# Will this change to a Trainium2 kernel pass its check?

The kernel runs 3 model parts in a row (pythia1b, helium, granmoe) on the 8 cores of one Trainium2 chip. It is written with Tile and Bass and kept as a source tree under src/, which a build step joins into one file. The check builds it, runs it in the instruction-level simulator with the race detector on, and compares the outputs with a reference. The source before the change passes.

## The change

~~~diff
--- a/src/granmoe/plan.py
+++ b/src/granmoe/plan.py
@@ -11,7 +11,7 @@
         self.angles = a("hid", 1024, "g_angles", [P, 2, 32], BF, (0, 2))
         self.w_o = a("mlp", 36864, "g_w_o", [P, 2, 1024], BF, (7, 9))
         self.keys = [a("hm", 3072 * j, f"g_keys{j}", [P, 24, 64], BF, (7, 8)) for j in range(3)]
-        self.v = [a("att", 5376 + 3072 * j, f"g_v{j}", [P, 24, 64], BF, (5, 9)) for j in range(3)]
+        self.v = [a("early", 40960 + 3072 * j, f"g_v{j}", [P, 24, 64], BF, (8, 9)) for j in range(3)]
         self.kt = a("early", 0, "g_kt", [P, PAIRS, KEYS], BF, (8, 9))
         self.y1 = a("early", 14336, "g_y1", [P, K, ROWS], BF, (9, 10))
         self.sq = a("early", 14720, "g_sq", [P, K, ROWS], BF, (9, 9))
--- a/src/helium/plan.py
+++ b/src/helium/plan.py
@@ -14,8 +14,7 @@
         self.h = [a("part", 6144 + 3072 * j, f"h{j}", [P, 8, ROWS], BF, (7, 7)) for j in range(2)]
         self.hid = [a("hid", 384 * f, f"h_hid{f}", [P, ROWS], BF, (7, 8)) for f in range(len(FF))]
         self.part = a("part", 6144, "h_part", [P, 16, ROWS], BF, (8, 9))
-        self.recv = a("early", 8192, "h_recv", [P, 8, 2, ROWS], BF, (9, 10))
-        self.recv_dram = k.nc.dram_tensor("h_recv_dram", [P, 8, 2, ROWS], BF)
+        self.recv = a("att", 5376, "h_recv", [P, 8, 2, ROWS], BF, (5, 10))
         self.last = a("small", 11520, "last_part", [P, 8, 24], BF, (8, 9))
         self.last_recv = a("small", 0, "last_recv", [P, 8, 8, 24], BF, (0, 9))
         self.own = [a("small", 7680 + 384 * j, f"h_own{j}", [P, ROWS], BF, (9, 10)) for j in range(2)]
--- a/src/schedule.py
+++ b/src/schedule.py
@@ -16,8 +16,8 @@
     k = Kernel(tc, ins, outs)
     setup.place(k)
     k.py, k.he, k.gr = PythiaPlan(k), HeliumPlan(k), GranmoePlan(k)
-    targets = [*k.py.recv[LATE], *k.py.recv[EARLY], *k.py.y, k.he.last_recv, k.gr.recv, k.he.all_rows, k.py.all_rows[EARLY]]
-    drams = [k.he.recv_dram[:, :, :, :], k.py.all_rows[LATE][:, :, :, :]]
+    targets = [*k.py.recv[LATE], *k.py.recv[EARLY], *k.py.y, k.he.last_recv, k.he.recv, k.gr.recv, k.he.all_rows, k.py.all_rows[EARLY]]
+    drams = [k.py.all_rows[LATE][:, :, :, :]]
     with tc.manual_schedule():
         k.x = Exchange(k, [t[:] for t in targets] + drams, 14)
         first_rows(k)
@@ -87,15 +87,15 @@
         k.stream.run(s, helium_load.down(k))
         k.stream.run(s, granmoe_load.cache(k, "k"))
         k.stream.run(s, granmoe_load.projections(k))
+    with Section(k) as s:
         k.stream.run(s, granmoe_load.cache(k, "v"))
         k.stream.run(s, granmoe_load.output(k))
-    with Section(k) as s:
         helium_down.tiles(k, s, range(8))
     k.x.send(k.he.last_recv[:], k.he.last[:], repeat="R p d t -> S p R d t")
     with Section(k) as s:
         helium_down.tiles(k, s, range(8, 16))
         output.zeros(k, s)
-    k.x.send(k.he.recv_dram[:, :, :, :], k.he.part[:], rearrange="R p (S a) t -> S p R a t")
+    k.x.send(k.he.recv[:], k.he.part[:], rearrange="R p (S a) t -> S p R a t")
 def granmoe(k):
     p = k.py
     k.x.send_home(p.all_rows[LATE][:, :, :, :], p.rows[LATE][:])
@@ -103,8 +103,6 @@
         down.tiles(k, s, EARLY, EVEN)
     k.x.scatter_parts(p.recv[EARLY][0][:], p.part[EARLY][0][:])
     with Section(k) as s:
-        mark = k.stream.load(s, k.he.recv, k.he.recv[:], k.he.recv_dram[:, :, :, :])
-        s.frees(mark, k.he.recv_dram)
         keys.pairs(k, s, range(12))
         down.tiles(k, s, EARLY, ODD[:3])
         h, squared = granmoe_norm.rows(k, s)
~~~

## Review

The diff moves g_v to early 40960, puts h_recv in SBUF at att 5376, and moves the v and output loads into a later Section. What order of sections, sends and loads does src/schedule.py set ahead of the helium and granmoe hunks?

~~~text
$ cat -n src/schedule.py | sed -n '1,80p'
1	from src.common import rows, setup
2	from src.common.exchange import Exchange
3	from src.common.kernel import Kernel
4	from src.common.names import ACT
5	from src.common.order import Section, wait
6	from src.granmoe import keys, load as granmoe_load, mix as granmoe_mix, norm as granmoe_norm, output, project as granmoe_project
7	from src.granmoe import rotation, scores as granmoe_scores
8	from src.granmoe.plan import Plan as GranmoePlan
9	from src.helium import down as helium_down, fold as helium_fold, gate, load as helium_load, norm as helium_norm
10	from src.helium.plan import Plan as HeliumPlan
11	from src.pythia1b import down, fold, load, mix, norm, project, scores, tables, up
12	from src.pythia1b.config import EARLY, LATE
13	from src.pythia1b.plan import Plan as PythiaPlan
14	EVEN, ODD = range(0, 16, 2), range(1, 16, 2)
15	def run(tc, ins, outs):
16	    k = Kernel(tc, ins, outs)
17	    setup.place(k)
18	    k.py, k.he, k.gr = PythiaPlan(k), HeliumPlan(k), GranmoePlan(k)
19	    targets = [*k.py.recv[LATE], *k.py.recv[EARLY], *k.py.y, k.he.last_recv, k.gr.recv, k.he.all_rows, k.py.all_rows[EARLY]]
20	    drams = [k.he.recv_dram[:, :, :, :], k.py.all_rows[LATE][:, :, :, :]]
21	    with tc.manual_schedule():
22	        k.x = Exchange(k, [t[:] for t in targets] + drams, 14)
23	        first_rows(k)
24	        attention_and_late_rows(k)
25	        late_exchange(k)
26	        helium(k)
27	        granmoe(k)
28	        ends(k)
29	        k.x.close()
30	    k.arena.close()
31	def first_rows(k):
32	    weights = load.weights(k)
33	    setup.early(k)
34	    with Section(k) as s:
35	        load.rows(k, s)
36	        k.stream.batch(s, k.small[0], k.vectors[0].loads(), k.nc.scalar)
37	        k.stream.batch(s, k.small[1], k.vectors[1].loads() + load.angles(k) + granmoe_load.angles(k), k.nc.sync)
38	        k.stream.run(s, weights)
39	        norm.emit(k, s)
40	    load.residual(k)
41	    project.emit(k)
42	    rotation.emit(k)
43	def attention_and_late_rows(k):
44	    p = k.py
45	    with Section(k) as s:
46	        k.stream.run(s, helium_load.gate_up(k, 0))
47	        scores.emit(k, s)
48	        up.tiles(k, s, LATE, (0, 1, 2))
49	        mix.turn(k, s, LATE)
50	        up.tiles(k, s, LATE, (3,))
51	        mix.values(k, s, LATE)
52	        up.tiles(k, s, LATE, (4,))
53	        mix.turn(k, s, EARLY)
54	        up.tiles(k, s, LATE, (5,))
55	        mix.values(k, s, EARLY)
56	        up.tiles(k, s, LATE, (6, 7))
57	        s.frees(k.mark["scores"], p.q, p.k)
58	    with Section(k) as s:
59	        tables.residual(k, s)
60	    for j, which in enumerate((EVEN, ODD)):
61	        with Section(k) as s:
62	            down.tiles(k, s, LATE, which)
63	        k.x.scatter_parts(p.recv[LATE][j][:], p.part[LATE][j][:])
64	def late_exchange(k):
65	    p = k.py
66	    with Section(k) as s:
67	        up.tiles(k, s, EARLY, (0, 1, 2))
68	        fold.tile(k, s, LATE, 0)
69	    k.x.gather_tiles(p.y[0][:], p.own[LATE][0][:])
70	    with Section(k) as s:
71	        fold.tile(k, s, LATE, 1)
72	    k.x.gather_tiles(p.y[1][:], p.own[LATE][1][:])
73	    with Section(k) as s:
74	        up.tiles(k, s, EARLY, (3, 4))
75	        wait(k.nc.sync, k.mark["hid", EARLY, 4])
76	        k.stream.run(s, helium_load.gate_up(k, 1))
77	        up.tiles(k, s, EARLY, (5, 6, 7))
78	        rows.turn(k, s, p.own[LATE], p.rows[LATE])
79	        k.nc.scalar.preload_act_table(ACT.Sqrt)
80	def helium(k):
~~~

Lines 15 to 29 give the phases, and 64 to 79 the one before the hunk. How do helium, granmoe and ends use h_recv and the v load?

~~~text
$ cat -n src/schedule.py | sed -n '80,150p'
80	def helium(k):
81	    with Section(k) as s:
82	        gains = helium_norm.gains(k, s)
83	        gate.emit(k, s, gains, helium_norm.squares(k, s), range(4))
84	    with Section(k) as s:
85	        gate.emit(k, s, None, None, range(4, 7))
86	        keys.pad(k, s)
87	        k.stream.run(s, helium_load.down(k))
88	        k.stream.run(s, granmoe_load.cache(k, "k"))
89	        k.stream.run(s, granmoe_load.projections(k))
90	        k.stream.run(s, granmoe_load.cache(k, "v"))
91	        k.stream.run(s, granmoe_load.output(k))
92	    with Section(k) as s:
93	        helium_down.tiles(k, s, range(8))
94	    k.x.send(k.he.last_recv[:], k.he.last[:], repeat="R p d t -> S p R d t")
95	    with Section(k) as s:
96	        helium_down.tiles(k, s, range(8, 16))
97	        output.zeros(k, s)
98	    k.x.send(k.he.recv_dram[:, :, :, :], k.he.part[:], rearrange="R p (S a) t -> S p R a t")
99	def granmoe(k):
100	    p = k.py
101	    k.x.send_home(p.all_rows[LATE][:, :, :, :], p.rows[LATE][:])
102	    with Section(k) as s:
103	        down.tiles(k, s, EARLY, EVEN)
104	    k.x.scatter_parts(p.recv[EARLY][0][:], p.part[EARLY][0][:])
105	    with Section(k) as s:
106	        mark = k.stream.load(s, k.he.recv, k.he.recv[:], k.he.recv_dram[:, :, :, :])
107	        s.frees(mark, k.he.recv_dram)
108	        keys.pairs(k, s, range(12))
109	        down.tiles(k, s, EARLY, ODD[:3])
110	        h, squared = granmoe_norm.rows(k, s)
111	        down.tiles(k, s, EARLY, ODD[3:4])
112	        root = granmoe_norm.root(k, s, squared)
113	        there = granmoe_project.emit(k, s, h, root)
114	        down.tiles(k, s, EARLY, ODD[4:5])
115	        new = granmoe_project.turn(k, s, there)
116	        down.tiles(k, s, EARLY, ODD[5:6])
117	        there = granmoe_scores.emit(k, s)
118	        down.tiles(k, s, EARLY, ODD[6:8])
119	    k.x.scatter_parts(p.recv[EARLY][1][:], p.part[EARLY][1][:])
120	    with Section(k) as s:
121	        there = granmoe_mix.turn(k, s, there)
122	        there = granmoe_mix.values(k, s, there, new)
123	        output.project(k, s, there)
124	    k.x.send(k.gr.recv[:], k.gr.part[:], repeat="R p n -> S p R n")
125	    with Section(k) as s:
126	        marks = [helium_fold.tile(k, s, j) for j in range(2)]
127	        rows.turn(k, s, k.he.own, k.he.rows, *marks)
128	    k.x.send_home(k.he.all_rows[:], k.he.rows[:])
129	    rows.store(k, p.rows[LATE], p.all_rows[LATE][:, :, :, :], k.outs[0], 192)
130	def ends(k):
131	    p = k.py
132	    with Section(k) as s:
133	        fold.tile(k, s, EARLY, 0)
134	    with Section(k) as s:
135	        there = fold.tile(k, s, EARLY, 1)
136	        rows.turn(k, s, p.own[EARLY], p.rows[EARLY], there)
137	    k.x.send_home(p.all_rows[EARLY][:], p.rows[EARLY][:])
138	    with Section(k) as s:
139	        output.finish(k, s)
140	    k.nc.scalar.dma_start(out=k.outs[2][:, :], in_=k.gr.rows[:])
141	    rows.store(k, k.he.rows, k.he.all_rows[:], k.outs[1], 0)
142	    rows.store(k, p.rows[EARLY], p.all_rows[EARLY][:], k.outs[0], 0)
~~~

The plan hunks place tiles by region name, offset and phases such as (5, 10), and no line read so far shows who else lies there. Which tiles in src/ are placed in att and early, and at which offsets and phases?

~~~text
$ grep -rnE '"(att|early)"|def (place|a)\b|arena' src
src/schedule.py:30:    k.arena.close()
src/common/arena.py:8:    "early": 61440,
src/common/arena.py:10:    "att": 14592,
src/common/arena.py:19:        self.guard = nc.sbuf_tensor("arena", [128, sum(REGIONS.values())], mybir.dt.uint8)
src/common/arena.py:28:    def place(self, region, at, name, shape, dtype, phases):
src/common/setup.py:4:def place(k):
src/common/setup.py:5:    place = k.arena.place
src/common/vectors.py:8:        place = k.arena.place
src/common/kernel.py:2:from src.common.arena import Arena
src/common/kernel.py:9:        self.arena = Arena(tc.nc)
src/pythia1b/plan.py:5:        a = k.arena.place
src/pythia1b/plan.py:6:        self.w_k = a("early", 0, "w_k", [P, K, 256], BF, (0, 2))
src/pythia1b/plan.py:7:        self.w_q = a("early", 8192, "w_q", [P, K, 256], BF, (0, 2))
src/pythia1b/plan.py:8:        self.w_v = a("early", 16384, "w_v", [P, K, 256], BF, (0, 2))
src/pythia1b/plan.py:9:        self.x = [a("early", 24576 + 4096 * i, f"x{i}", [P, 2048], BF, (0, 1)) for i in range(3)]
src/pythia1b/plan.py:10:        self.xt = a("early", 36864, "xt", [P, K, ROWS], BF, (1, 2))
src/pythia1b/plan.py:11:        self.ha = a("early", 49152, "ha", [P, K, ROWS], BF, (1, 2))
src/pythia1b/plan.py:16:        self.stats = a("att", 5376, "stats", [P, 3, 4, 6], F32, (1, 1))
src/pythia1b/plan.py:17:        self.mv = a("att", 5664, "mv", [P, 3, 5], F32, (1, 1))
src/pythia1b/plan.py:20:        self.xc = a("att", 0, "xc", [P, 3, 256], BF, (1, 6))
src/pythia1b/plan.py:21:        self.angles = [a("att", 1536 + 384 * i, f"angles{i}", [P, 3, 64], BF, (0, 1)) for i in range(2)]
src/pythia1b/plan.py:22:        self.xct = a("att", 2304, "xct", [P, 2, ROWS], BF, (0, 10))
src/pythia1b/plan.py:23:        self.cos = a("att", 3840, "cos", [64, ROWS], BF, (0, 2))
src/pythia1b/plan.py:24:        self.sin = a("att", 4608, "sin", [64, ROWS], BF, (0, 2))
src/pythia1b/plan.py:25:        self.k = a("att", 5376, "k", [P, 2, ROWS], BF, (2, 4))
src/pythia1b/plan.py:26:        self.q = a("att", 6912, "q", [P, 2, ROWS], BF, (2, 4))
src/pythia1b/plan.py:27:        self.v = a("att", 8448, "v", [P, 3, 256], BF, (2, 4))
src/pythia1b/plan.py:28:        self.turn = a("att", 9984, "turn", [64, 2, ROWS], F32, (2, 2))
src/pythia1b/plan.py:29:        self.p = [a("att", 9984 + 768 * i, f"p{i}", [Q, ROWS], BF, (3, 4)) for i in range(4)]
src/pythia1b/plan.py:30:        self.pt = [a("att", 3840, "pt_early", [P, 2, HALF], BF, (4, 4)), a("att", 13056, "pt_late", [P, 3, HALF], BF, (4, 4))]
src/pythia1b/plan.py:31:        self.mix = [a("att", 1536, "mix_early", [P, 2, HALF], BF, (4, 9)), a("att", 4608, "mix_late", [P, 2, HALF], BF, (4, 5))]
src/pythia1b/plan.py:39:        self.all_rows = [a("early", 32768, "all_rows0", [Q, 8, 2, 256], BF, (9, 10)), k.nc.dram_tensor("all_rows1", [Q, 8, 2, 256], BF)]
src/granmoe/plan.py:5:        a = k.arena.place
src/granmoe/plan.py:14:        self.v = [a("att", 5376 + 3072 * j, f"g_v{j}", [P, 24, 64], BF, (5, 9)) for j in range(3)]
src/granmoe/plan.py:15:        self.kt = a("early", 0, "g_kt", [P, PAIRS, KEYS], BF, (8, 9))
src/granmoe/plan.py:16:        self.y1 = a("early", 14336, "g_y1", [P, K, ROWS], BF, (9, 10))
src/granmoe/plan.py:17:        self.sq = a("early", 14720, "g_sq", [P, K, ROWS], BF, (9, 9))
src/granmoe/plan.py:18:        self.h = a("early", 15104, "g_h", [P, K, ROWS], BF, (9, 9))
src/granmoe/plan.py:19:        self.root = a("early", 15488, "g_root", [P, ROWS], F32, (9, 9))
src/granmoe/plan.py:20:        self.qkv = a("early", 15584, "g_qkv", [P, 2, ROWS], BF, (9, 9))
(58 lines in all)
~~~

Output was 40 of 58 lines, so src/helium/plan.py and the end of the granmoe list are missing. Printed so far, early holds all_rows0 from 32768 and att holds k, q, v and p until phase 4. Which helium tiles lie in early at 40960 to 50176, where three g_v tiles of 24 x 64 x 2 = 3072 bytes go?

~~~text
$ cat -n src/helium/plan.py | sed -n '1,40p'
1	from src.common.names import BF, F32, P
2	from src.helium.config import FF, K, PARTS, ROWS
3	class Plan:
4	    def __init__(self, k):
5	        a = k.arena.place
6	        self.w_gate = [a("early", at, f"w_gate{i}", [P, K, PARTS[i][1]], BF, (3, 7)) for i, at in enumerate((0, 32768))]
7	        self.w_up = [a("early", at, f"h_w_up{i}", [P, K, PARTS[i][1]], BF, (3, 7)) for i, at in enumerate((16384, 44544))]
8	        self.w_down = [a("mlp", 8192 * (1 + i), f"h_w_down{i}", [P, 2, 2048], BF, (7, 8)) for i in range(3)]
9	        self.w_down.append(a("mlp", 32768, "h_w_down3", [P, 1, 2048], BF, (7, 8)))
10	        self.g = [a("early", 56320 + 768 * i, f"g{i}", [P, ROWS], F32, (7, 7)) for i in range(2)]
11	        self.u = [a("early", 57856 + 768 * i, f"u{i}", [P, ROWS], F32, (7, 7)) for i in range(2)]
12	        self.root = a("early", 59392, "root", [P, ROWS], F32, (7, 7))
13	        self.sq = [a("hm", 9216 + 1536 * i, f"sq{i}", [P, 4, ROWS], BF, (7, 7)) for i in range(2)]
14	        self.h = [a("part", 6144 + 3072 * j, f"h{j}", [P, 8, ROWS], BF, (7, 7)) for j in range(2)]
15	        self.hid = [a("hid", 384 * f, f"h_hid{f}", [P, ROWS], BF, (7, 8)) for f in range(len(FF))]
16	        self.part = a("part", 6144, "h_part", [P, 16, ROWS], BF, (8, 9))
17	        self.recv = a("early", 8192, "h_recv", [P, 8, 2, ROWS], BF, (9, 10))
18	        self.recv_dram = k.nc.dram_tensor("h_recv_dram", [P, 8, 2, ROWS], BF)
19	        self.last = a("small", 11520, "last_part", [P, 8, 24], BF, (8, 9))
20	        self.last_recv = a("small", 0, "last_recv", [P, 8, 8, 24], BF, (0, 9))
21	        self.own = [a("small", 7680 + 384 * j, f"h_own{j}", [P, ROWS], BF, (9, 10)) for j in range(2)]
22	        self.rows = a("small", 10496, "h_rows", [96, 2, 256], BF, (9, 10))
23	        self.all_rows = a("early", 24576, "h_all_rows", [96, 8, 2, 256], BF, (9, 10))
~~~

The arena lines 8 and 28 and the phases arguments are unexplained. Does src/common/arena.py refuse overlapping tiles by phase, and what dependency does it make?

~~~text
$ cat -n src/common/arena.py | sed -n '1,60p'
1	from concourse import mybir
2	from src.common.names import BF, F32
3	REGIONS = {
4	    "const": 2816,
5	    "late": 12288,
6	    "small": 12288,
7	    "mlp": 73728,
8	    "early": 61440,
9	    "hm": 12288,
10	    "att": 14592,
11	    "hid": 6144,
12	    "part": 12288,
13	    "tail": 4864,
14	}
15	class Arena:
16	    def __init__(self, nc):
17	        self.nc = nc
18	        self.base, at = (nc.sbuf_base + 31) // 32 * 32, 0
19	        self.guard = nc.sbuf_tensor("arena", [128, sum(REGIONS.values())], mybir.dt.uint8)
20	        self.guard.__enter__()
21	        self.start = {}
22	        for name, size in REGIONS.items():
23	            self.start[name] = at
24	            at += size
25	        self.placed = []
26	    def close(self):
27	        self.guard.__exit__(None, None, None)
28	    def place(self, region, at, name, shape, dtype, phases):
29	        size = {BF: 2, F32: 4}[dtype]
30	        for n in shape[1:]:
31	            size *= n
32	        assert at % 32 == 0 and at + size <= REGIONS[region], (name, at, size, REGIONS[region])
33	        lo = self.start[region] + at
34	        for other, a, b, life in self.placed:
35	            if lo < b and a < lo + size:
36	                assert phases[0] > life[1] or life[0] > phases[1], f"{name} {phases} meets {other} {life}"
37	        self.placed.append((name, lo, lo + size, phases))
38	        return self.nc.alloc_sbuf_tensor_at(name, shape, dtype, offset=self.base + lo)
~~~

The hunk moves k.stream.run of the v cache and of the output weights behind a Section boundary. On which queue and after which waits does src/common/stream.py issue a load?

~~~text
$ cat -n src/common/stream.py | sed -n '1,60p'
1	from src.common.order import Count, wait
2	LANES = 8
3	class Stream:
4	    def __init__(self, k):
5	        self.nc = k.nc
6	        self.lanes = [Count(k.tc, f"lane{i}") for i in range(LANES)]
7	        self.last = [None] * LANES
8	        self.turn = 0
9	    def load(self, s, tensor, dst, src, queue=None):
10	        i = self.turn % LANES
11	        self.turn += 1
12	        queue = queue or self.nc.sync
13	        wait(queue, self.last[i])
14	        self.last[i] = self.lanes[i].up(queue.dma_start(out=dst, in_=src), by=16)
15	        s.frees(self.last[i], tensor)
16	        return self.last[i]
17	    def batch(self, s, count, loads, queue):
18	        for _, dst, src in loads:
19	            mark = count.up(queue.dma_start(out=dst, in_=src), by=16)
20	        s.frees(mark, *(tensor for tensor, _, _ in loads))
21	        return mark
22	    def run(self, s, loads):
23	        for tensor, dst, src in loads:
24	            self.load(s, tensor, dst, src)
~~~

stream.py lines 9 to 16: the wait that src/common/stream.py itself puts before a load is for the earlier mark of one of 8 lanes, so nothing there waits for the gate weights under g_v; arena.py lines 34 to 36 check phases only at build. Hazard one: g_v loads overwriting w_gate1 and h_w_up1 (early 32768 and 44544). What do Section, frees and wait in src/common/order.py order?

~~~text
$ cat -n src/common/order.py | sed -n '1,80p'
1	class Count:
2	    def __init__(self, tc, name):
3	        self.name, self.sem = name, tc.alloc_semaphore(name)
4	        self.n = 0
5	        self.entry = 0
6	        self.seen = {}
7	    def up(self, inst, after=None, by=1):
8	        if after is not None and after[1] > after[0].entry:
9	            inst.wait_op(after[0].sem, after[1] - after[0].entry, "sem-ge")
10	        inst.then_inc(self.sem, by)
11	        self.n += by
12	        return self, self.n
13	def wait(engine, *marks):
14	    for mark in marks:
15	        if mark is None:
16	            continue
17	        count, value = mark
18	        if value > count.entry and value > count.seen.get(engine, 0):
19	            engine.wait_ge(count.sem, value - count.entry)
20	            count.seen[engine] = value
21	class Section:
22	    def __init__(self, k):
23	        self.k, self.done, self.last, self.constants = k, {}, {}, {}
24	    def __enter__(self):
25	        for count in self.k.counts:
26	            count.entry = count.n
27	            count.seen = {}
28	        self.guard = self.k.tc.tile_critical(done=self.done)
29	        self.guard.__enter__()
30	        self.banks = {}
31	        self.k.section = self
32	        return self
33	    def frees(self, mark, *tensors):
34	        count, value = mark
35	        assert value > count.entry, "a mark from before this section"
36	        for t in tensors:
37	            before = self.last.get((t.name, count.name))
38	            self.last[t.name, count.name] = (count, max(value, before[1] if before else 0), t)
39	    def __exit__(self, *exc):
40	        if exc[0] is None:
41	            for bank in self.banks.values():
42	                if bank.free is not None and bank.free[1] > bank.free[0].entry:
43	                    self.frees(bank.free, bank.tensor)
44	            for count, value, t in self.last.values():
45	                self.done.setdefault((count.sem, value - count.entry), []).append(t[:])
46	            for count in self.k.counts:
47	                if count.n > count.entry:
48	                    self.done.setdefault((count.sem, count.n - count.entry), [])
49	            if self.done:
50	                self.done[next(iter(self.done))].extend(t[:] for t in self.constants.values())
51	            self.k.section = None
52	        return self.guard.__exit__(*exc)
~~~

Schedule lines 19 to 22 hand targets and drams to Exchange. Hazard two: peers write h_recv at att 5376 where k, q, v and p0 lie until phase 4; hazard three: readers of h_recv lost the stream mark of line 106. What do send and the other methods wait for, and how is arrival shown?

~~~text
$ cat -n src/common/exchange.py | sed -n '1,80p'
1	from concourse.replica_groups import get_cc_xor_peer_info
2	from src.common.names import CORES, ENG
3	ALL = [list(range(CORES))]
4	ARMS = 128
5	class Exchange:
6	    def __init__(self, k, targets, slots):
7	        self.k = k
8	        self.guard = k.tc.collective(replica_groups=ALL, shared_outs=targets, sems=slots)
9	        self.cc = self.guard.__enter__()
10	        self.slot = 0
11	    def close(self):
12	        self.guard.__exit__(None, None, None)
13	    def send(self, dst, src, **pattern):
14	        sem = self.cc.sems[self.slot]
15	        self.slot += 1
16	        inc = self.cc.remote_dma_broadcast_einops(dst, src, remote_sem=sem, **pattern)
17	        self.cc.wait_inc(sem, inc, acquire=[dst])
18	    def scatter_parts(self, dst, src):
19	        self.send(dst, src, rearrange="R p S t -> S p R t")
20	    def gather_tiles(self, dst, src):
21	        self.send(dst, src, repeat="R p t -> S p R t")
22	    def send_home(self, dst, src):
23	        sem = self.cc.sems[self.slot]
24	        self.slot += 1
25	        for arm in self.k.tc.SwitchCoreId([ENG.Pool], n=ARMS):
26	            rank = arm.logical % CORES
27	            if rank:
28	                peer = get_cc_xor_peer_info(arm.logical, rank)
29	                self.cc.remote_dma(dst[:, rank], src, remote_sem=sem, pid=peer.peer_pid, routing_id=peer.peer_routing_id, dma_engine_mask=peer.peer_dma_mask)
30	            else:
31	                masks = (get_cc_xor_peer_info(arm.logical + r, r).peer_dma_mask for r in range(1, CORES))
32	                self.cc.wait_inc(sem, sum(mask.bit_count() for mask in masks), acquire=[dst])
33	    def at_home(self, engine):
34	        for arm in self.k.tc.SwitchCoreId([engine], n=ARMS):
35	            if arm.logical % CORES == 0:
36	                yield
~~~

The gate tiles under g_v at early are w_gate1 and h_w_up1 by helium plan lines 6 and 7. Which engine reads them in gate.emit, called at schedule lines 83 and 85, and which frees or marks follow?

~~~text
$ cat -n src/helium/gate.py | sed -n '1,60p'
1	from src.common.names import ACT, ALU, P
2	from src.common.order import wait
3	from src.helium.config import FF, K, ROWS
4	def half(k, s, bank, w, f, at, marks=None):
5	    nc, p, n = k.nc, k.he, FF[f]
6	    wait(nc.tensor, bank.free)
7	    order = [2 * r + j for j in range(2) for r in range(8)]
8	    for i, c in enumerate(order):
9	        wait(nc.tensor, marks and marks[i])
10	        inst = nc.tensor.matmul(bank.f[0:n, at:at + ROWS], lhsT=w[f // 4][:, c, f % 4 * P:f % 4 * P + n], rhs=p.h[c % 2][:, c // 2, :], start=i == 0, stop=i == K - 1)
11	    return k.pe.up(inst)
12	def finish(k, s, bank, f, up, root):
13	    nc, p, n = k.nc, k.he, FF[f]
14	    g, u = p.g[f % 2], p.u[f % 2]
15	    wait(nc.vector, up, root, k.mark.get(("g", f % 2)))
16	    a = k.dve.up(nc.vector.tensor_tensor(out=g[0:n], in0=bank.f[0:n, 0:ROWS], in1=p.root[0:n], op=ALU.mult))
17	    wait(nc.scalar, a)
18	    b = k.act.up(nc.scalar.activation(out=g[0:n], in_=g[0:n], func=ACT.Silu))
19	    bank.free = k.dve.up(nc.vector.tensor_tensor(out=u[0:n], in0=bank.f[0:n, ROWS:2 * ROWS], in1=p.root[0:n], op=ALU.mult))
20	    wait(nc.vector, b, bank.free)
21	    there = k.dve.up(nc.vector.tensor_tensor(out=p.hid[f][0:n], in0=g[0:n], in1=u[0:n], op=ALU.mult))
22	    k.mark["g", f % 2] = there
23	    s.frees(there, p.hid[f], g, u, p.root)
24	    s.frees(b, g)
25	def emit(k, s, gains, squares, which):
26	    p = k.he
27	    for f in which:
28	        bank = k.banks.next(s)
29	        half(k, s, bank, p.w_gate, f, 0, gains if f == 0 else None)
30	        if f == 0:
31	            next(squares), next(squares)
32	        up = half(k, s, bank, p.w_up, f, ROWS)
33	        if f == 0:
34	            next(squares), next(squares)
35	            k.mark["root"] = next(squares)
36	        finish(k, s, bank, f, up, k.mark["root"])
37	    s.frees(up, p.w_gate[f // 4], p.w_up[f // 4], *p.h)
~~~

gate.py 10 and 37 put the reads of w_gate1 and h_w_up1 on nc.tensor, with the mark of f = 6 in frees; order.py 45 to 52 passes it to tile_critical's done. exchange.py 17 acquires dst by wait_inc. Which further granmoe tiles lie in early 40960 to 50176 or att 5376 to 11520, so that arena.py 36 would assert?

~~~text
$ cat -n src/granmoe/plan.py | sed -n '1,50p'
1	from src.common.names import BF, F32, P
2	from src.granmoe.config import K, KEYS, PAIRS, ROWS
3	class Plan:
4	    def __init__(self, k):
5	        a = k.arena.place
6	        self.w_q = a("tail", 0, "g_w_q", [P, K, P], BF, (0, 9))
7	        self.w_kv = a("tail", 2048, "g_w_kv", [P, K, P], BF, (0, 9))
8	        self.rot = a("tail", 4096, "g_rot", [P, 3, P], BF, (0, 9))
9	        self.sel = a("hid", 0, "g_sel", [P, 2, P], BF, (0, 2))
10	        self.swp = a("hid", 512, "g_swp", [P, 2, P], BF, (0, 2))
11	        self.angles = a("hid", 1024, "g_angles", [P, 2, 32], BF, (0, 2))
12	        self.w_o = a("mlp", 36864, "g_w_o", [P, 2, 1024], BF, (7, 9))
13	        self.keys = [a("hm", 3072 * j, f"g_keys{j}", [P, 24, 64], BF, (7, 8)) for j in range(3)]
14	        self.v = [a("att", 5376 + 3072 * j, f"g_v{j}", [P, 24, 64], BF, (5, 9)) for j in range(3)]
15	        self.kt = a("early", 0, "g_kt", [P, PAIRS, KEYS], BF, (8, 9))
16	        self.y1 = a("early", 14336, "g_y1", [P, K, ROWS], BF, (9, 10))
17	        self.sq = a("early", 14720, "g_sq", [P, K, ROWS], BF, (9, 9))
18	        self.h = a("early", 15104, "g_h", [P, K, ROWS], BF, (9, 9))
19	        self.root = a("early", 15488, "g_root", [P, ROWS], F32, (9, 9))
20	        self.qkv = a("early", 15584, "g_qkv", [P, 2, ROWS], BF, (9, 9))
21	        self.qb = a("early", 15680, "g_qb", [P, PAIRS * 52], BF, (9, 9))
22	        self.vn = a("early", 16928, "g_vn", [ROWS, 64], BF, (9, 9))
23	        self.p = a("early", 17056, "g_p", [48, KEYS], BF, (9, 9))
24	        self.pt = a("early", 17728, "g_pt", [P, 3, 48], BF, (9, 9))
25	        self.mix = a("early", 18016, "g_mix", [P, 2, ROWS], BF, (9, 9))
26	        self.y2 = a("early", 18112, "g_y2", [P, K, ROWS], BF, (10, 10))
27	        self.rows = a("early", 18496, "g_rows", [ROWS, 1024], BF, (10, 10))
28	        self.soft = a("early", 20544, "g_soft", [48, 4], F32, (9, 9))
29	        self.part = a("small", 11904, "g_part", [P, 192], BF, (9, 10))
30	        self.recv = a("small", 3072, "g_recv", [P, 8, 192], BF, (0, 10))
~~~

Hazard one and the lane semaphores now rest on tile_critical, which order.py 28 opens with done. The lines of order.py do not show what it waits for. What do the library lines say of entry and exit waits?

~~~text
$ grep -rnE 'tile_critical|shared_outs|def wait_inc|acquire=|acquire:' docs
(library or docs, not printed)
~~~

granmoe/plan.py shows its early tiles ending at 20544 plus g_soft, [48, 4] F32, so none reaches 40960, and no other att tile is there. The grep pointed to 02-tile.md lines 86 to 89 and 118 to 140. What do those lines say a section waits for at entry, and what does done= guard?

~~~text
$ cat -n docs/trainium-docs/programming-models/02-tile.md | sed -n '84,160p'
(library or docs, not printed)
~~~

Lines 153 to 157 of 02-tile.md say these things, among others, of a section with done=. An instruction in it is still held back by what came earlier on its tensors. Tensors which alloc_sbuf_tensor_at placed on shared bytes under different names are aliases, and Tile orders accesses to them across a section's edges, though not inside a body. An increment of a listed semaphore is held until the section before has reached its full count. The peer chain through the late exchange was read at schedule and exchange level but not engine by engine. Does the changed kernel pass the check?

## Verdict

1. g_v moves to early 40960 to 50176 (three tiles of 24 x 64 x 2 bytes), under w_gate1 (from 32768) and h_w_up1 (from 44544). all_rows0 ends at 32768 + 8 x 2 x 256 x 2 = 40960, and the granmoe tiles end below it; no phase conflict was seen (arena.py 34 to 36).
2. Gate tiles 4 to 6 read the old weights on nc.tensor; gate.py 37 frees them with the last mark. stream.py 9 to 16 waits only on a lane, so inside that Section the loads would race. The diff moves them behind the boundary, at which Tile orders accesses to differently named tensors that alloc_sbuf_tensor_at placed on shared bytes; order.py 45 to 52 lists the gate weights in done= with their last mark. Closed.
3. Lanes cross one more boundary. Values count from entry, and this core's increment of a listed semaphore in a body is held until the section before has reached its full count. Closed.
4. h_recv at att 5376 to 11520 lies over k, q, v, turn, p0 and p1, among others, with phases that end by phase 4. Peers write it after schedule line 98. Every core first scatters LATE parts (line 63) and gathers (69, 72), and each send has a wait_inc (exchange.py 13 to 17). This likely orders those uses before the writes; the engine-by-engine chain was not read and is weighed as open.
5. The load at 106 is gone; acquire=[dst] on h_recv likely orders the fold at line 126. helium_fold was not read.
6. The heaviest risk is step 2, and it is closed; the kernel likely passes.

Forecast: passes.

## The check

~~~text
tile_stack_pythia1b_helium_granmoe.py: 48 modules, 1310 lines
Relative error of output 0 in the simulator: 4.121e-03
Relative error of output 1 in the simulator: 4.894e-03
Relative error of output 2 in the simulator: 5.016e-03
1 passed
~~~

## What the pass rests on

The check passed, with relative errors of 4.121e-03, 4.894e-03 and 5.016e-03. This patch moves the v load alone back ahead of the Section boundary and leaves the output load behind it. Does the boundary between the gate reads of w_gate1 and h_w_up1 and the g_v load at early 40960 carry the safety?

The Section boundary behind gate.emit for tiles 4 to 6 makes the g_v loads on nc.sync wait for the matmul reads of w_gate1 and h_w_up1 on nc.tensor, whose bytes g_v now shares. Tile adds no waits between the instructions of one Section's body, and the only wait in stream.load is for an earlier load of its lane. With the v load back in the gate's Section, nothing orders it after the last gate matmuls, so the run should stop with a race on early 40960 to 50176 or a read of bytes that g_v has overwritten.

~~~diff
--- a/src/schedule.py
+++ b/src/schedule.py
@@ -87,8 +87,8 @@
         k.stream.run(s, helium_load.down(k))
         k.stream.run(s, granmoe_load.cache(k, "k"))
         k.stream.run(s, granmoe_load.projections(k))
+        k.stream.run(s, granmoe_load.cache(k, "v"))
     with Section(k) as s:
-        k.stream.run(s, granmoe_load.cache(k, "v"))
         k.stream.run(s, granmoe_load.output(k))
         helium_down.tiles(k, s, range(8))
     k.x.send(k.he.last_recv[:], k.he.last[:], repeat="R p d t -> S p R d t")
~~~

The build should accept it; the simulator run likely fails with a RaceCondition between a g_v load and a gate matmul, or with a conflicting read of w_gate1 or h_w_up1 that g_v overwrote.

~~~text
tile_stack_pythia1b_helium_granmoe.py: 48 modules, 1310 lines
E   concourse.bass_interp.WorkerRaceCondition: Worker process crashed during simulation: 1 (exit code 1), 2 (exit code 1), 3 (exit code 1), 4 (exit code 1), 5 (exit code 1), 6 (exit code 1), 7 (exit code 1), 8 (exit code 1)
E   Worker 1 raised bass_rust.RaceCondition: Single-core race (core 0)
E   READ(timed_kernel/w_gate1_177) without proper synchronization with prior op WRITE(timed_kernel/g_v0_218) that updates lane7 to 80, but this READ only waited on lane7 >= 48. The prior op is SDMA packets on HWDGE queue of SP (qSPDynamicHW) engines 0,1,2,3,4,5,6,7,8,9,10,11,12,13,14,15 (#53 on engine 0).
E   Prior Instruction I-1852 :  SP DMACopy wait:S[lane7]>=64 out=[dt.bfloat16@timed_kernel/g_v0_218_set:[[1536, 128], [64, 24], [1, 64]]] in=[dt.bfloat16@granmoe_v_past_set:[[64, 128], [20480, 24], [1, 64]]] queue=qSPDynamicHW mode=Copy oob_is_err=True cce_op=AluOpType.bypass single_packet=False ant_dge_precooked=True  update:S[lane7]+=16 layer=timed_kernel
E   Current Instruction I-1724 :  PE Matmult out=[dt.float32@bank2_set:[[512, 128], [1, 192]]] in=[dt.bfloat16@timed_kernel/h0_191_set+1152:[[1536, 128], [1, 192]], dt.bfloat16@timed_kernel/w_gate1_177_set+4416:[[5888, 128], [1, 128]]] start_tensor_calc=False stop_tensor_calc=False tile_size=(128, 128) tile_position=(0, 0)  layer=timed_kernel
E   Prior WRITE AP: PhysicalAccessPattern(ap=[[1536, 128], [64, 24], [1, 64]], offset=0, dtype=dt.bfloat16, dynamic_ap_info=None, memref='timed_kernel/g_v0_218', memsetref='timed_kernel/g_v0_218_set', shape_register=None, bass_ap=None)
E   Current READ AP: PhysicalAccessPattern(ap=[[5888, 128], [1, 128]], offset=4416, dtype=dt.bfloat16, dynamic_ap_info=None, memref='timed_kernel/w_gate1_177', memsetref='timed_kernel/w_gate1_177_set', shape_register=None, bass_ap=None)
E   Shadow view of prior WRITE:1041
E   Shadow view of current READ:1177
E   Prior Instruction Traceback:
E     File "test_sim_stack_pythia1b_helium_granmoe.py", line 1161, in test_tile_stack_pythia1b_helium_granmoe
E       _rtest()
E     File "test_sim_stack_pythia1b_helium_granmoe.py", line 867, in test_tile_stack_pythia1b_helium_granmoe
E       _ret = tile_stack_pythia1b_helium_granmoe_kernel(tc, ins, outs)
E     File "src/main.py:15, in tile_stack_pythia1b_helium_granmoe_kernel
E       schedule__run(tc, ins, outs)
E     File "src/schedule.py:26, in schedule__run
E       schedule__helium(k)
E     File "src/schedule.py:90, in schedule__helium
E       k.stream.run(s, granmoe_load__cache(k, "v"))
E     File "src/common/stream.py:24, in run
E       self.load(s, tensor, dst, src)
E     File "src/common/stream.py:14, in load
E       self.last[i] = self.lanes[i].up(queue.dma_start(out=dst, in_=src), by=16)
E   Current Instruction Traceback:
E     File "test_sim_stack_pythia1b_helium_granmoe.py", line 1161, in test_tile_stack_pythia1b_helium_granmoe
E       _rtest()
E     File "test_sim_stack_pythia1b_helium_granmoe.py", line 867, in test_tile_stack_pythia1b_helium_granmoe
E       _ret = tile_stack_pythia1b_helium_granmoe_kernel(tc, ins, outs)
E     File "src/main.py:15, in tile_stack_pythia1b_helium_granmoe_kernel
E       schedule__run(tc, ins, outs)
E     File "src/schedule.py:26, in schedule__run
E       schedule__helium(k)
E     File "src/schedule.py:85, in schedule__helium
E       helium_gate__emit(k, s, None, None, range(4, 7))
E     File "src/helium/gate.py:29, in helium_gate__emit
E       helium_gate__half(k, s, bank, p.w_gate, f, 0, gains if f == 0 else None)
E     File "src/helium/gate.py:10, in helium_gate__half
E       inst = nc.tensor.matmul(bank.f[0:n, at:at + helium_config__ROWS], lhsT=w[f // 4][:, c, f % 4 * common_names__P:f % 4 * common_names__P + n], rhs=p.h[c % 2][:, c // 2, :], start=i == 0, stop=i == helium_config__K - 1)
E   caused by RuntimeError: in instruction I-1724: OpDebugInfo(OpDebugInfoData { op_name: None, tensorizer_id: None, filename: Some("tile_stack_pythia1b_helium_granmoe.py"), lineno: Some(778), bass_funcname: Some("helium_gate__half"), kernel_name: Some("test_tile_stack_pythia1b_helium_granmoe:timed_kernel"), 
E   (The other workers' errors are in this exception's `raised`, and on stderr.)
1 failed
~~~

## Why

The change places g_v at early 40960, on bytes of w_gate1 and h_w_up1, which the gate matmuls on nc.tensor read (src/helium/gate.py). The wait that src/common/stream.py itself puts before a load is for an earlier load of its lane. The changed src/schedule.py starts the v load in the Section after those matmuls, and the check passed. With that load alone moved back, worker 1 raised RaceCondition: the read of w_gate1 had waited for lane7 >= 48, while the write of g_v0 brings lane7 to 80. The runs do not isolate what orders the peers' writes to h_recv at att 5376, or its readers. In these runs, the v load raced when it shared both a Section and bytes with the gate matmuls, and held with other bytes in that Section or shared bytes in the next.

Read before the verdict: src/schedule.py:1-80, src/schedule.py:80-150, src/helium/plan.py:1-40, src/common/arena.py:1-60, src/common/stream.py:1-60, src/common/order.py:1-80, src/common/exchange.py:1-80, src/helium/gate.py:1-60, src/granmoe/plan.py:1-50, docs/trainium-docs/programming-models/02-tile.md:84-160.
